# Will this change to a Trainium2 kernel pass its check?

The kernel runs 3 model parts in a row (gptneo, difft, gpt2xl) on the 8 cores of one Trainium2 chip. It is written with Tile and Bass and kept as a source tree under src/, which a build step joins into one file. The check builds it, runs it in the instruction-level simulator with the race detector on, and compares the outputs with a reference. The source before the change passes.

## The change

~~~diff
--- a/src/common/sems.py
+++ b/src/common/sems.py
@@ -6,7 +6,7 @@
     "at_pe", "at_v", "at_x",
     "ex_pe", "ex_v", "ex_a",
     "res", "res_pe", "fin",
-    "cut_pe", "cut_v", "cut_a", "tab_pe", "tab_v",
+    "cut_v", "tab_pe", "tab_v",
     "hc", "rt_v", "ds_pe", "ds_v", "ds_x", "ds_w", "dw_pe", "dw_v", "dm_a", "sg_a",
     "in_v", "in_a", "q_v", "xa_pe", "xa_v", "xa_a", "f_v", "f_a", "f_r",
     "tx0", "tx1", "txh0", "txh1", "txy", "txx",
--- a/src/difft/plan.py
+++ b/src/difft/plan.py
@@ -48,7 +48,8 @@
         *(Load("d_w" + n, getattr(m, "d_w" + n)[:], matrix(k, n), gate) for n in "qkv"), Load("d_wo", m.d_wo[:], matrix(k, "o", E), gate),
     ]
 def gate_loads(k, gate):
-    return [Load("d_gate", k.m.d_gate[:], matrix(k, "mgate"), gate), Load("d_up", k.m.d_up[:], matrix(k, "mup"), gate)]
-def down_load(k, gate):
-    return [Load("d_dn", k.m.d_dn[:], matrix(k, "mdown"), gate)]
+    return [Load("d_gate", k.m.d_gate[:], matrix(k, "mgate"), gate)]
+def ffn_loads(k, gate):
+    gate = [*gate, (k.s.ag_i1, 16)]
+    return [Load("d_up", k.m.d_up[:], matrix(k, "mup"), gate), Load("d_dn", k.m.d_dn[:], matrix(k, "mdown"), gate)]
 
--- a/src/difft/prep.py
+++ b/src/difft/prep.py
@@ -1,22 +1,23 @@
-from src.common.ctx import ACT, ALU, BF16
+from src.common.ctx import ACT, ALU, BF16, G
 from src.common.stream import landed
 from src.difft.config import CUT, E, MIX_GAIN, T
 from src.loads import J
 def cut(k, at, n):
-    m, s, dve = k.m, k.s, k.dve
+    m, s, dve, b = k.m, k.s, k.dve, n % G
     lam = m.lamc[:].rearrange("p (i j) -> p i j", j=2)
     dve.tensor_tensor(out=m.lamp[:], in0=lam[:, :, 0], in1=lam[:, :, 1], op=ALU.mult).then_inc(s.cut_v, 1)
     k.pe.wait_ge(s.cut_v, 1)
-    k.pe.matmul(k.bank[7][:, :2], m.ones[:E, :], m.lamp[:], start=True, stop=True).then_inc(s.cut_pe, 1)
-    k.act.wait_ge(s.cut_pe, 1)
-    k.act.activation(out=m.lame[:], in_=k.bank[7][:, :2], func=ACT.Exp).then_inc(s.cut_a, 1)
-    dve.wait_ge(s.cut_a, 1)
+    k.pe.wait_ge(s.gfree[b], n // G)
+    k.pe.matmul(k.bank[b][:, :2], m.ones[:E, :], m.lamp[:], start=True, stop=True).then_inc(s.gfull[b], 1)
+    k.act.wait_ge(s.gfull[b], n // G + 1)
+    k.act.activation(out=m.lame[:], in_=k.bank[b][:, :2], func=ACT.Exp).then_inc(s.gfree[b], 1)
+    dve.wait_ge(s.gfree[b], n // G + 1)
     dve.memset(m.cutv[:], 1.0).then_inc(s.cut_v, 1)
     dve.wait_ge(s.cut_v, 2)
     dve.scalar_tensor_tensor(
         out=m.cutv[:, 1:2], in0=m.lame[:, 1:2], scalar=-CUT, in1=m.lame[:, 0:1], op0=ALU.add, op1=ALU.subtract
     ).then_inc(s.cut_v, 1)
-    k.pe.wait_ge(s.cut_a, 1)
+    return n + 1
 def tables(k, at, n):
     m, s, pe, dve = k.m, k.s, k.pe, k.dve
     for name in ("cos0", "cos1", "sin0", "sin1"):
--- a/src/gpt2xl/plan.py
+++ b/src/gpt2xl/plan.py
@@ -11,12 +11,12 @@
             t[r, 2 * (A * r + i) + 1, i] = 1
         t[r, :, A] = r == 7
     return t.reshape(8 * 128, 8)
-def matrices(k, keys, qkv, out, up, down):
+def matrices(k, keys, qkv, out):
     arena.row(k, keys, ("x_k", [128, B * 2, 128], BF16))
     arena.row(k, qkv, ("x_wq", [P, C, COLS], BF16), ("x_wk", [P, C, COLS], BF16), ("x_wv", [P, C, COLS], BF16))
     arena.row(k, qkv, ("x_v", [128, B * 2, 128], BF16))
-    arena.row(k, up, ("x_up", [P, C, HID], BF16))
-    arena.row(k, down, ("x_dn", [128, M, D], BF16))
+    arena.row(k, keys, ("x_up", [P, C, HID], BF16))
+    arena.row(k, qkv, ("x_dn", [128, M, D], BF16))
     return arena.row(k, out, ("x_wo", [128, HP, D], BF16), ("yrow", [80, 2048], BF16))
 def work(k, at):
     at = arena.row(k, at, ("xo", [16, 1536], BF16))
@@ -57,9 +57,10 @@
     return cache(k, "k", k.m.x_k[:], gate)
 def value_load(k, gate):
     return cache(k, "v", k.m.x_v[:], gate)
-def up_load(k, gate):
-    return tall("x_up", k.m.x_up[:], rows(k, "up"), gate)
-def down_loads(k, gate):
+def up_load(k):
+    return tall("x_up", k.m.x_up[:], rows(k, "up"), [(k.s.xa_pe, 1)])
+def down_loads(k):
+    gate = [(k.s.xa_pe, 4)]
     down = k.ins["gpt2xl_w_down"]
     return [
         Load("x_dn", k.m.x_dn[:, : M - 1, :], down[: HID - LAST, :].rearrange("(c p) n -> p c n", p=128), gate),
--- a/src/gptneo/exchange.py
+++ b/src/gptneo/exchange.py
@@ -13,9 +13,10 @@
     m, s = k.m, k.s
     e, q = E[f"o{g}"], Q[f"o{g}"]
     x = m.res[:, :, tokens(g)]
+    if e == 0:
+        k.pe.wait_ge(s.res, 2)
+        k.dve.wait_ge(s.res, 2)
     ps = own.fold(k, e, (getattr(s, f"a2a_o{g}"), exchange.SENDERS), [m.recv[:, t, :] for t in GROUPS[g]], m.sel16, 128, C, A)
-    if e == 0:
-        k.dve.wait_ge(s.res, 2)
     own.add(k, e, x, ps, x)
     own.sums(k, e, q, x, 128, C, mean=True)
 def attn_norm(k, at, n, g, load):
--- a/src/layout.py
+++ b/src/layout.py
@@ -45,7 +45,7 @@
     qkv = dplan.attention(k, front)
     first = qkv + 24576
     ends = [dplan.first(k, first) - up, dplan.gates(k, up) - down, dplan.work(k, down) - end]
-    ends.append(xplan.matrices(k, front, qkv, first, up, gather) - up)
+    ends.append(xplan.matrices(k, front, qkv, first) - up)
     ends.append(xplan.work(k, down + 12800) - end)
     print("layout", end, k.nc.sbuf_usable_end - k.base - end, ends)
     assert max(ends) <= 0
--- a/src/schedule.py
+++ b/src/schedule.py
@@ -54,23 +54,25 @@
         if t == 2:
             for i in range(1, 7):
                 steps.insert(2 * i, (consts.vectors, i))
-            steps += [(consts.settle,), (dprep.cut,)]
+            steps.append((consts.settle,))
         if t == 3:
             steps.insert(3, (own_in.load, 0))
             steps.insert(8, (own_in.load, 1))
         steps = [s for s in steps if len(s) == 1 or s[0] is consts.vectors or 0 <= s[1] < neo.T]
+        if t == 3:
+            steps.insert(10, (exchange.attn_fold, 0))
         if t == 4:
-            steps.insert(0, (exchange.attn_fold, 0))
-            steps.insert(5, (exchange.attn_norm, 0, False))
+            steps = [
+                (qkv.queries, 4), (exchange.attn_norm, 0, False), (qkv.keys, 4), (attn.scores, 3), (qkv.values, 4), (attn.weights, 3), (attn.mix, 3), (oproj.tile, 3)
+            ]
         n = go(k, at, n, *steps)
     return n
 def feed(k, at, n):
     up, down = (lambda g, j: (ffn.up, g, j)), (lambda g, u: (ffn.down, g, u))
     n = go(
-        k, at, n, (attn.scores, 4), (attn.weights, 4), (attn.mix, 4), up(0, 0), (oproj.tile, 4), (load, dplan.attention_loads, ("o", 4)),
-        (load, xplan.qkv_loads, ("o", 4)), up(0, 1), up(0, 2), (exchange.attn_fold, 1), up(0, 3),
-        (exchange.attn_norm, 1, True), down(0, 0), down(0, 1), (exchange.attn_fold, 2), down(0, 2), down(0, 3), (exchange.attn_norm, 2, True),
-        *(down(0, u) for u in range(4, 8)),
+        k, at, n, (attn.scores, 4), (dprep.cut,), up(0, 0), (attn.weights, 4), up(0, 1), (attn.mix, 4), up(0, 2), (oproj.tile, 4),
+        (load, dplan.attention_loads, ("o", 4)), (load, xplan.qkv_loads, ("o", 4)), (exchange.attn_fold, 1), up(0, 3), (exchange.attn_norm, 1, True),
+        down(0, 0), down(0, 1), down(0, 2), (exchange.attn_fold, 2), down(0, 3), down(0, 4), (exchange.attn_norm, 2, True), *(down(0, u) for u in range(5, 8)),
     )
     n = go(
         k, at, n, *(up(1, j) for j in range(4)), (dex.enter_fold, 0), down(1, 0), (dex.enter_norm, 0, True), *(down(1, u) for u in range(1, 4)),
@@ -81,7 +83,7 @@
         k, at, n, (dqkv.heads, 0, q), (dqkv.heads, 0, kk), (dqkv.turn, 0, q), (dqkv.values, 0), (dqkv.turn, 0, kk), up(2, 0), (own.fetch,),
         (dattn.scores, 0), (dattn.weights, 0), up(2, 1), (dattn.turn, 0), up(2, 2), (own.fetch,), (dattn.mix, 0), up(2, 3),
         (load, dplan.gate_loads, ("up", 2)), (dattn.out, 0), down(2, 0), (doproj.tile, 0), (dex.enter_fold, 1), down(2, 1),
-        (dex.enter_norm, 1, True), down(2, 2), down(2, 3), (load, dplan.down_load, ("dn", 2)), (load, xplan.out_load, ("do", 0)),
+        (dex.enter_norm, 1, True), down(2, 2), down(2, 3), (load, dplan.ffn_loads, ("dn", 2)), (load, xplan.out_load, ("do", 0)),
     )
 def difft(k, at, n):
     q, kk = 0, 1
@@ -96,16 +98,13 @@
         k, at, n, (dqkv.heads, 2, q), (dqkv.heads, 2, kk), (dqkv.turn, 2, q), (dqkv.values, 2), (dqkv.turn, 2, kk), (dex.fold_out, 0), (xenter.send,),
         (dattn.scores, 3), (rows.publish, 0, k.m.y0T[:], E["d2"], k.y0s[:, :, :]), (dattn.weights, 3), (dattn.turn, 3), (dattn.mix, 3),
         (dex.attn_fold, 1), (dattn.out, 3), (doproj.tile, 3), (load, xplan.key_load, ("do", 3)), (dex.attn_norm, 1, False), (xenter.norm, False),
-        (xenter.pick,), (xqkv.project,), (load, xplan.value_load, ("xq",)), (dex.attn_fold, 2), (dex.attn_norm, 2, False),
-        *((xkeys.turn, u) for u in range(12)),
+        (xenter.pick,), (xqkv.project,), (load, xplan.value_load, ("xq",)), (dex.attn_fold, 2), (dex.attn_norm, 2, False), *(up(1, c) for c in range(4)),
     )
-    n = go(
-        k, at, n, up(1, 0), (xattn.scores,), up(1, 1), (xattn.softmax,), up(1, 2), up(1, 3), (xattn.mix,), down(1, 0), (xblocks.oproj,),
-        (rows.arrived, 0), down(1, 1), down(1, 2), (xex.attn_out,), *(down(1, u) for u in range(3, 6)), *(up(2, c) for c in range(4)),
-    )
-    end = [(k.s.gfree[at["gu", 2, 3] % G], at["gu", 2, 3] // G + 1)]
+    keys = lambda first: [(xkeys.turn, u) for u in range(first, first + 4)]
     return go(
-        k, at, n, (load, lambda k: xplan.up_load(k, end)), (dex.fold_out, 1), down(2, 0), down(2, 1), down(2, 2), (load, xplan.down_loads, ("gd", 2)),
+        k, at, n, *keys(0), down(1, 0), down(1, 1), *keys(4), down(1, 2), down(1, 3), *keys(8), down(1, 4), (xattn.scores,), (load, xplan.up_load),
+        down(1, 5), (xattn.softmax,), up(2, 0), up(2, 1), (own.fetch,), (xattn.mix,), (load, xplan.down_loads), up(2, 2), (xblocks.oproj,), up(2, 3),
+        (rows.arrived, 0), (dex.fold_out, 1), down(2, 0), (xex.attn_out,), down(2, 1), down(2, 2),
     )
 def gpt2xl(k, at, n):
     go(
~~~

## Review

The diff moves x_up to the row at keys and x_dn to the row at qkv, and drops the arguments up and gather of xplan.matrices in src/layout.py. The question for this read of src/layout.py is which offsets keys, qkv, first and up take, and which other tiles are placed over the same bytes.

~~~text
$ cat -n src/layout.py | sed -n '1,60p'
1	from src.common import arena, consts, sems
2	from src.common.ctx import BF16, F32
3	from src.difft import config as dif
4	from src.difft import plan as dplan
5	from src.gpt2xl import config as xl
6	from src.gpt2xl import plan as xplan
7	from src.gptneo import config as neo
8	from src.gptneo import plan as nplan
9	def take(k):
10	    sems.take(k)
11	    place(k)
12	    arena.banks(k)
13	    consts.views(k)
14	def place(k):
15	    k.base = (k.nc.sbuf_usable_end - k.nc.sbuf_bytes_remaining + 31) // 32 * 32
16	    part = arena.row(
17	        k, 0,
18	        ("cb", [128, consts.COLS], BF16), ("ident", [128, 128], F32), ("hsel", [128, 2], F32), ("ones", [128, 128], F32), ("eps", [128, 1], F32),
19	        ("vc1", [128, neo.VECS], F32), ("vc2", [128, dif.VECS], F32), ("vc3", [xl.P, xl.VECS], F32), ("vc4", [128, xl.VECS4], F32), ("vc5", [xl.LAST, 1], F32),
20	        ("lamc", [dif.E, 4], F32), ("lamp", [dif.E, 2], F32), ("lame", [128, 2], F32), ("cutv", [128, 2], F32),
21	        ("x_core", [128, 8], F32), ("selown", [128, xl.A], BF16), ("x3", [128, xl.D], BF16),
22	        ("ex_sq", [128, 512], F32), ("ex_ta", [128, 512], F32), ("ex_st", [128, 64], F32), ("ex_mm", [128, 64], F32),
23	        ("ex_var", [128, 32], F32), ("ex_ln", [128, 32], F32), ("ex_rs", [128, 32], F32), ("hown0", [128, 512], BF16), ("hown1", [128, 512], BF16),
24	        ("res", [128, neo.C, neo.T * neo.A], F32), ("y0T", [128, neo.C, neo.T * neo.A], BF16),
25	    )
26	    recv = arena.row(k, part, ("part0", [128, 2, 2048], BF16), ("part1", [128, 2, 2048], BF16))
27	    arena.row(k, part, ("cst", [128, consts.COLS], F32), ("vrow0", [32, 128], BF16))
28	    arena.row(
29	        k, recv + 16384,
30	        ("vrow1", [neo.VECS - 32, 128], BF16), ("vrow2", [dif.VECS, 128], BF16), ("lamr", [4, dif.E], BF16),
31	        ("vrow3", [xl.VECS, xl.P], BF16), ("vrow4", [xl.VECS4, 128], BF16), ("vrow5", [1, xl.LAST], BF16),
32	    )
33	    gather = arena.row(k, recv, ("recv", [128, 5, 2048], BF16))
34	    arena.row(k, recv + 1024, ("d_recv", [128, 5, dif.D], BF16))
35	    arena.row(k, recv + 16384, ("x_recv", [xl.B, xl.D], BF16))
36	    front = arena.row(
37	        k, gather, ("hT0", [128, 8, 16, 32], BF16), ("hT1", [128, 8, 16, 32], BF16), ("hT2", [128, 8, 16, 16], BF16), ("hid", [128, 8, 2, 128], BF16)
38	    )
39	    arena.row(k, gather + 12288, ("xrow", [80, 2048], BF16))
40	    arena.row(k, gather + 4096, ("d_h0", [128, 8, 12, 16], BF16))
41	    arena.row(k, gather + 8192, ("d_h1", [128, 8, 12, 32], BF16))
42	    arena.row(k, gather + 16384, ("d_h2", [128, 8, 12, 16], BF16))
43	    up = nplan.front(k, front)
44	    down, end = nplan.ffn(k, up, up + 32768)
45	    qkv = dplan.attention(k, front)
46	    first = qkv + 24576
47	    ends = [dplan.first(k, first) - up, dplan.gates(k, up) - down, dplan.work(k, down) - end]
48	    ends.append(xplan.matrices(k, front, qkv, first, up, gather) - up)
49	    ends.append(xplan.work(k, down + 12800) - end)
50	    print("layout", end, k.nc.sbuf_usable_end - k.base - end, ends)
51	    assert max(ends) <= 0
~~~

Line 48 passes front as keys and qkv as qkv, so x_up now begins with x_k at front and x_dn begins with x_wq and x_v at qkv; lines 45 and 47 place further difft tiles. The question for src/difft/plan.py is where d_up and d_dn lie among those tiles.

~~~text
$ cat -n src/difft/plan.py | sed -n '1,56p'
1	from src.common import arena
2	from src.common.ctx import BF16, F32
3	from src.common.stream import Load
4	from src.difft.config import C, D, E, H, M, T, V
5	def attention(k, at):
6	    return arena.row(
7	        k, at,
8	        ("d_wq", [128, C, H * E], BF16), ("d_wk", [128, C, H * E], BF16), ("d_wv", [128, C, V], BF16), ("d_wo", [E, H, D], BF16),
9	        ("cs", [E, 2, T * 128], BF16), ("d_k", [E, H, T * 128], BF16), ("d_v", [128, T, V], BF16),
10	        ("ghb", [128, V], F32), ("csr", [128, 2, T, 2, 48], BF16), ("ghr", [128, V], BF16),
11	    )
12	def first(k, at):
13	    return arena.row(
14	        k, at,
15	        ("hc_0", [128, C, 1, 128], BF16), ("d_q_0", [E, H, 128], BF16), ("qb_0", [E, 2, H, 128], BF16), ("rt1_0", [E, 256], F32), ("rt2_0", [E, 256], F32),
16	        ("d_p_0", [128, H, 128], BF16), ("d_pT_0", [128, 1, 128], BF16), ("d_sq_0", [128, V], BF16), ("d_mix_0", [128, V], BF16), ("d_mixT_0", [E, H, 128], BF16),
17	        ("d_st_0", [128, 16], F32),
18	    )
19	def gates(k, at):
20	    return arena.row(
21	        k, at,
22	        ("d_gate", [128, C, M * 128], BF16), ("d_up", [128, C, M * 128], BF16), ("sg0", [128, 256], F32), ("sg1", [128, 256], F32),
23	        ("y1T", [128, C, T * 16], BF16), ("rt1_1", [E, 512], F32), ("rt2_1", [E, 512], F32),
24	    )
25	def work(k, at):
26	    return arena.row(
27	        k, at,
28	        ("d_dn", [128, M, D], BF16), ("hc_1", [128, C, 2, 128], BF16), ("d_q_1", [E, H, T * 128], BF16), ("qb_1", [E, 2, H, 256], BF16),
29	        ("d_p_1", [128, H, 512], BF16), ("d_p_2", [128, H, 512], BF16), ("d_pT_1", [128, T, 128], BF16), ("d_sq_1", [128, V], BF16),
30	        ("d_mix_1", [128, V], BF16), ("d_mix_2", [128, V], BF16), ("d_mixT_1", [E, H, 128], BF16), ("d_mixT_2", [E, H, 128], BF16),
31	        ("d_st_1", [128, 16], F32), ("d_st_2", [128, 16], F32),
32	    )
33	def single(k, name, i):
34	    return getattr(k.m, f"{name}_{min(i, 1)}")
35	def double(k, name, i):
36	    return getattr(k.m, f"{name}_{2 - i % 2 if i else 0}")
37	def small(k):
38	    i, m = k.ins, k.m
39	    row = lambda name, at: Load("d_" + name, m.vrow2[at : at + C, :], i["difft_" + name].rearrange("(c p) -> c p", p=128))
40	    return [row("g_a", 0), row("g_m", C), Load("lam", m.lamr[:], i["difft_lam"][:, :])]
41	def matrix(k, name, p=128):
42	    return k.ins["difft_w_" + name].rearrange("(c p) n -> p c n", p=p)
43	def attention_loads(k, gate):
44	    i, m = k.ins, k.m
45	    turn = lambda name, j, half: Load(f"{name}{half}", m.csr[:, j, :, half, :], i["difft_" + name].rearrange("(t p) f -> p t f", p=128), gate)
46	    return [
47	        turn("cos", 0, 0), turn("cos", 0, 1), turn("sin", 1, 0), turn("sin", 1, 1), Load("g_h", m.ghr[:], i["difft_g_h"][:].partition_broadcast(128), gate),
48	        *(Load("d_w" + n, getattr(m, "d_w" + n)[:], matrix(k, n), gate) for n in "qkv"), Load("d_wo", m.d_wo[:], matrix(k, "o", E), gate),
49	    ]
50	def gate_loads(k, gate):
51	    return [Load("d_gate", k.m.d_gate[:], matrix(k, "mgate"), gate), Load("d_up", k.m.d_up[:], matrix(k, "mup"), gate)]
52	def down_load(k, gate):
53	    return [Load("d_dn", k.m.d_dn[:], matrix(k, "mdown"), gate)]
~~~

The hunk in src/gpt2xl/plan.py changes the rows of x_up and x_dn and gives their loads the gates xa_pe at 1 and xa_pe at 4. The question for this file is which sizes x_k, x_v, x_wq, x_up, x_dn and the work tiles have, and how tall and cache build the loads.

~~~text
$ cat -n src/gpt2xl/plan.py | sed -n '1,72p'
1	import numpy as np
2	from concourse import bass
3	from src.common import arena
4	from src.common.ctx import BF16, F32
5	from src.common.stream import Load
6	from src.gpt2xl.config import A, B, C, COLS, D, E, H, HID, HP, LAST, M, P, STEP, VECS4
7	def core_table():
8	    t = np.zeros((8, 128, 8), np.float32)
9	    for r in range(8):
10	        for i in range(A):
11	            t[r, 2 * (A * r + i) + 1, i] = 1
12	        t[r, :, A] = r == 7
13	    return t.reshape(8 * 128, 8)
14	def matrices(k, keys, qkv, out, up, down):
15	    arena.row(k, keys, ("x_k", [128, B * 2, 128], BF16))
16	    arena.row(k, qkv, ("x_wq", [P, C, COLS], BF16), ("x_wk", [P, C, COLS], BF16), ("x_wv", [P, C, COLS], BF16))
17	    arena.row(k, qkv, ("x_v", [128, B * 2, 128], BF16))
18	    arena.row(k, up, ("x_up", [P, C, HID], BF16))
19	    arena.row(k, down, ("x_dn", [128, M, D], BF16))
20	    return arena.row(k, out, ("x_wo", [128, HP, D], BF16), ("yrow", [80, 2048], BF16))
21	def work(k, at):
22	    at = arena.row(k, at, ("xo", [16, 1536], BF16))
23	    arena.row(k, at, ("ptd", [128, B, 4, H], BF16))
24	    return arena.row(
25	        k, at,
26	        ("x_ta", [128, 8, B], F32), ("x3n", [128, D], BF16), ("x_h", [P, C, B], BF16), ("x_bn", [128, 4, 6], F32), ("x_mv", [128, 2], F32),
27	        ("x_ln", [128, 1], F32), ("x_rs", [128, 1], F32), ("x_own", [P, C, A], F32), ("x_qkv", [128, 6, B], F32),
28	        ("qd", [128, B, H, 2], BF16), ("kd", [128, HP, B], F32), ("x_s", [128, 4, B], F32), ("x_p", [B, 4, H, 32], BF16),
29	        ("x_psx", [B, H, E], BF16), ("x_x", [128, H, B], BF16), ("x_mx", [B, H], F32), ("x_m2", [B, H], F32), ("x_nm", [B, H], F32),
30	        ("x_r", [B, H], F32), ("x_t", [B, H], F32), ("x_es", [B, H], F32), ("x_den", [B, H], F32), ("x_ri", [B, H], F32),
31	        ("x_psf", [B, H], F32), ("x_tv", [128, HP * B], F32), ("x_mix", [128, HP, B], BF16), ("x_h2", [P, 8, C, A], BF16),
32	        ("x_pre", [128, M, B], F32), ("x_hid", [128, M, B], BF16), ("y2T", [P, C, A], BF16),
33	    )
34	def small(k):
35	    i, m = k.ins, k.m
36	    vec = lambda v: i["gpt2xl_" + v]
37	    own = lambda v: vec(v)[bass.ds(k.pid * STEP, COLS)].rearrange("(c p) -> c p", p=128)
38	    return [
39	        Load("x_core", m.x_core[:], k.nc.inline_tensor(core_table(), name="core_table")[bass.ds(k.pid * 128, 128), :]),
40	        *(Load("x_" + v, m.vrow3[j * C : j * C + C, :], vec(v).rearrange("(c p) -> c p", p=P)) for j, v in enumerate(("g_a", "b_a", "b_o", "g_m", "b_m", "b_down"))),
41	        *(Load("x_" + v, m.vrow4[2 * j : 2 * j + 2, :], own(v)) for j, v in enumerate(("b_q", "b_k", "b_v"))),
42	        Load("x_b_up", m.vrow4[6:VECS4, :], vec("b_up")[: HID - LAST].rearrange("(c p) -> c p", p=128)),
43	        Load("x_b_last", m.vrow5[:], vec("b_up")[HID - LAST :].rearrange("(c p) -> c p", c=1)),
44	    ]
45	def cache(k, name, dst, gate):
46	    src = k.ins[f"gpt2xl_{name}_past"][:, bass.ds(k.pid * 3, H), :, :].rearrange("b h (t u) e -> (h t) b (u e)", u=4)
47	    return [Load(f"x_{name}", dst.rearrange("p (b u) e -> p b (u e)", u=2), src, gate)]
48	def tall(name, dst, src, gate):
49	    return [Load(name, dst[:96], src[:96], gate), Load(name + "_4", dst[96:], src[96:], gate)]
50	def rows(k, name):
51	    return k.ins["gpt2xl_w_" + name].rearrange("(c p) n -> p c n", p=P)
52	def qkv_loads(k, gate):
53	    return [ld for n in "qkv" for ld in tall("x_w" + n, getattr(k.m, "x_w" + n)[:], rows(k, n)[:, :, bass.ds(k.pid * STEP, COLS)], gate)]
54	def out_load(k, gate):
55	    return [Load("x_wo", k.m.x_wo[:], k.ins["gpt2xl_w_o"][bass.ds(k.pid * STEP, COLS), :].rearrange("(c p) n -> p c n", p=128), gate)]
56	def key_load(k, gate):
57	    return cache(k, "k", k.m.x_k[:], gate)
58	def value_load(k, gate):
59	    return cache(k, "v", k.m.x_v[:], gate)
60	def up_load(k, gate):
61	    return tall("x_up", k.m.x_up[:], rows(k, "up"), gate)
62	def down_loads(k, gate):
63	    down = k.ins["gpt2xl_w_down"]
64	    return [
65	        Load("x_dn", k.m.x_dn[:, : M - 1, :], down[: HID - LAST, :].rearrange("(c p) n -> p c n", p=128), gate),
66	        Load("x_dl", k.m.x_dn[:LAST, M - 1, :], down[HID - LAST :, :], gate),
67	    ]
~~~

Those lines showed the tiles, with x_up still at up and x_dn at down; by the diff x_up comes to share front with x_k, and x_dn to share qkv with x_wq, x_wk, x_wv and x_v. The numeric sizes need the constants. The question for src/schedule.py is how the phases of the hunks are ordered, and where own.fetch and xex steps follow.

~~~text
$ cat -n src/schedule.py | sed -n '42,121p'
42	    k.pid = k.sp.partition_id()
43	    stream.issue(k, J, rest(dplan.small(k) + xplan.small(k)))
44	    k.act.preload_act_table_set(own.TABLE)
45	    consts.fill(k)
46	    n = go(k, at, 0, (norm_in.stats, 0))
47	    consts.build(k)
48	    n = go(k, at, n, (norm_in.scale, 0), (norm_in.turn, 0, 0), (norm_in.turn, 0, 1))
49	    for t in range(neo.T):
50	        steps = [
51	            (norm_in.stats, t + 1), (qkv.queries, t), (attn.scores, t - 1), (norm_in.scale, t + 1), (qkv.keys, t), (norm_in.turn, t + 1, 0),
52	            (attn.weights, t - 1), (qkv.values, t), (attn.mix, t - 1), (norm_in.turn, t + 1, 1), (oproj.tile, t - 1),
53	        ]
54	        if t == 2:
55	            for i in range(1, 7):
56	                steps.insert(2 * i, (consts.vectors, i))
57	            steps += [(consts.settle,), (dprep.cut,)]
58	        if t == 3:
59	            steps.insert(3, (own_in.load, 0))
60	            steps.insert(8, (own_in.load, 1))
61	        steps = [s for s in steps if len(s) == 1 or s[0] is consts.vectors or 0 <= s[1] < neo.T]
62	        if t == 4:
63	            steps.insert(0, (exchange.attn_fold, 0))
64	            steps.insert(5, (exchange.attn_norm, 0, False))
65	        n = go(k, at, n, *steps)
66	    return n
67	def feed(k, at, n):
68	    up, down = (lambda g, j: (ffn.up, g, j)), (lambda g, u: (ffn.down, g, u))
69	    n = go(
70	        k, at, n, (attn.scores, 4), (attn.weights, 4), (attn.mix, 4), up(0, 0), (oproj.tile, 4), (load, dplan.attention_loads, ("o", 4)),
71	        (load, xplan.qkv_loads, ("o", 4)), up(0, 1), up(0, 2), (exchange.attn_fold, 1), up(0, 3),
72	        (exchange.attn_norm, 1, True), down(0, 0), down(0, 1), (exchange.attn_fold, 2), down(0, 2), down(0, 3), (exchange.attn_norm, 2, True),
73	        *(down(0, u) for u in range(4, 8)),
74	    )
75	    n = go(
76	        k, at, n, *(up(1, j) for j in range(4)), (dex.enter_fold, 0), down(1, 0), (dex.enter_norm, 0, True), *(down(1, u) for u in range(1, 4)),
77	        (dprep.tables,), *(down(1, u) for u in range(4, 8)),
78	    )
79	    q, kk = 0, 1
80	    return go(
81	        k, at, n, (dqkv.heads, 0, q), (dqkv.heads, 0, kk), (dqkv.turn, 0, q), (dqkv.values, 0), (dqkv.turn, 0, kk), up(2, 0), (own.fetch,),
82	        (dattn.scores, 0), (dattn.weights, 0), up(2, 1), (dattn.turn, 0), up(2, 2), (own.fetch,), (dattn.mix, 0), up(2, 3),
83	        (load, dplan.gate_loads, ("up", 2)), (dattn.out, 0), down(2, 0), (doproj.tile, 0), (dex.enter_fold, 1), down(2, 1),
84	        (dex.enter_norm, 1, True), down(2, 2), down(2, 3), (load, dplan.down_load, ("dn", 2)), (load, xplan.out_load, ("do", 0)),
85	    )
86	def difft(k, at, n):
87	    q, kk = 0, 1
88	    up, down = (lambda g, c: (dffn.up, g, c)), (lambda g, u: (dffn.down, g, u))
89	    n = go(
90	        k, at, n, (dex.attn_fold, 0), (dex.attn_norm, 0, True), (dqkv.heads, 1, q), (dqkv.heads, 1, kk), (dqkv.turn, 1, q), (dex.enter_fold, 2),
91	        (dqkv.values, 1), (dqkv.turn, 1, kk), (dex.enter_norm, 2, False), (dattn.scores, 1), up(0, 0), (dattn.weights, 1), (dattn.turn, 1),
92	        (own.fetch,), (dattn.scores, 2), up(0, 1), (own.fetch,), (dattn.mix, 1), (dattn.weights, 2), up(0, 2), (dattn.out, 1), (doproj.tile, 1),
93	        (dattn.turn, 2), up(0, 3), (own.fetch,), (dattn.mix, 2), down(0, 0), down(0, 1), down(0, 2), (dattn.out, 2), (doproj.tile, 2),
94	    )
95	    n = go(
96	        k, at, n, (dqkv.heads, 2, q), (dqkv.heads, 2, kk), (dqkv.turn, 2, q), (dqkv.values, 2), (dqkv.turn, 2, kk), (dex.fold_out, 0), (xenter.send,),
97	        (dattn.scores, 3), (rows.publish, 0, k.m.y0T[:], E["d2"], k.y0s[:, :, :]), (dattn.weights, 3), (dattn.turn, 3), (dattn.mix, 3),
98	        (dex.attn_fold, 1), (dattn.out, 3), (doproj.tile, 3), (load, xplan.key_load, ("do", 3)), (dex.attn_norm, 1, False), (xenter.norm, False),
99	        (xenter.pick,), (xqkv.project,), (load, xplan.value_load, ("xq",)), (dex.attn_fold, 2), (dex.attn_norm, 2, False),
100	        *((xkeys.turn, u) for u in range(12)),
101	    )
102	    n = go(
103	        k, at, n, up(1, 0), (xattn.scores,), up(1, 1), (xattn.softmax,), up(1, 2), up(1, 3), (xattn.mix,), down(1, 0), (xblocks.oproj,),
104	        (rows.arrived, 0), down(1, 1), down(1, 2), (xex.attn_out,), *(down(1, u) for u in range(3, 6)), *(up(2, c) for c in range(4)),
105	    )
106	    end = [(k.s.gfree[at["gu", 2, 3] % G], at["gu", 2, 3] // G + 1)]
107	    return go(
108	        k, at, n, (load, lambda k: xplan.up_load(k, end)), (dex.fold_out, 1), down(2, 0), down(2, 1), down(2, 2), (load, xplan.down_loads, ("gd", 2)),
109	    )
110	def gpt2xl(k, at, n):
111	    go(
112	        k, at, n, (xblocks.up,), (dex.fold_out, 2), (rows.publish, 1, k.m.y1T[:], E["e2"], k.y1s[:, :, :]), (xblocks.down,), (rows.arrived, 1),
113	        (xex.fold_out,), (rows.publish, 2, k.m.y2T[:], E["x1"], k.y2s[:, :, :]), (rows.arrived, 2),
114	    )
~~~

Those lines did show the order: line 104 has xex.attn_out before the dex.fold_out 1 of line 108, and the diff swaps them. What load gates and own.fetch do is not shown there. The hazard is an exchange order fixed elsewhere; this grep asks where E, Q and own.fetch are defined, and which steps use them in src/.

~~~text
$ grep -rnE '^E, Q|^(E|Q|ORDER) ?=|import.*\bE, Q|\bE\[|\bQ\[|def fetch|def load|own\.(fold|fetch)|xa_pe|xa_v\b|xa_a\b' src
src/gptneo/own_in.py:5:def load(k, at, n, half):
src/gptneo/plan.py:20:def loads(k, consts):
src/gptneo/ffn.py:44:    part, after = exchange.buffer(k, E[f"d{g}"])[0], exchange.free(k, E[f"d{g}"])
src/gptneo/ffn.py:58:        send(k, g, E[f"d{g}"], n, getattr(s, f"a2a_d{g}"))
src/gptneo/exchange.py:4:from src.order import E, Q
src/gptneo/exchange.py:14:    e, q = E[f"o{g}"], Q[f"o{g}"]
src/gptneo/exchange.py:16:    ps = own.fold(k, e, (getattr(s, f"a2a_o{g}"), exchange.SENDERS), [m.recv[:, t, :] for t in GROUPS[g]], m.sel16, 128, C, A)
src/gptneo/exchange.py:23:    e, q = E[f"o{g}"], Q[f"o{g}"]
src/gptneo/out.py:7:    e = E[f"d{g}"]
src/gptneo/out.py:9:    ps = own.fold(k, e, (getattr(s, f"a2a_d{g}"), exchange.SENDERS), [m.recv[:, t, :] for t in GROUPS[g]], m.sel16, 128, C, A)
src/gptneo/oproj.py:11:    part = exchange.buffer(k, E[f"o{g}"])[0][:, t - GROUPS[g][0], :]
src/gptneo/oproj.py:12:    after = exchange.free(k, E[f"o{g}"])
src/gptneo/oproj.py:26:        send(k, g, E[f"o{g}"], n + 3, getattr(s, f"a2a_o{g}"))
src/schedule.py:37:def load(k, at, n, make, *slots):
src/schedule.py:81:        k, at, n, (dqkv.heads, 0, q), (dqkv.heads, 0, kk), (dqkv.turn, 0, q), (dqkv.values, 0), (dqkv.turn, 0, kk), up(2, 0), (own.fetch,),
src/schedule.py:82:        (dattn.scores, 0), (dattn.weights, 0), up(2, 1), (dattn.turn, 0), up(2, 2), (own.fetch,), (dattn.mix, 0), up(2, 3),
src/schedule.py:92:        (own.fetch,), (dattn.scores, 2), up(0, 1), (own.fetch,), (dattn.mix, 1), (dattn.weights, 2), up(0, 2), (dattn.out, 1), (doproj.tile, 1),
src/schedule.py:93:        (dattn.turn, 2), up(0, 3), (own.fetch,), (dattn.mix, 2), down(0, 0), down(0, 1), down(0, 2), (dattn.out, 2), (doproj.tile, 2),
src/schedule.py:97:        (dattn.scores, 3), (rows.publish, 0, k.m.y0T[:], E["d2"], k.y0s[:, :, :]), (dattn.weights, 3), (dattn.turn, 3), (dattn.mix, 3),
src/schedule.py:112:        k, at, n, (xblocks.up,), (dex.fold_out, 2), (rows.publish, 1, k.m.y1T[:], E["e2"], k.y1s[:, :, :]), (xblocks.down,), (rows.arrived, 1),
src/schedule.py:113:        (xex.fold_out,), (rows.publish, 2, k.m.y2T[:], E["x1"], k.y2s[:, :, :]), (rows.arrived, 2),
src/common/consts.py:23:def loads(k):
src/common/own.py:4:def fetch(k, at, n):
src/common/sems.py:11:    "in_v", "in_a", "q_v", "xa_pe", "xa_v", "xa_a", "f_v", "f_a", "f_r",
src/order.py:2:E = {name: i for i, name in enumerate(ROWS)}
src/order.py:3:Q = {name: i for i, name in enumerate(r for r in ROWS if r[0] != "e" and r != "x1")}
src/difft/ffn.py:44:    part, after = exchange.buffer(k, E[f"e{g}"])[0], exchange.free(k, E[f"e{g}"])
src/difft/ffn.py:57:        send(k, g, E[f"e{g}"], n, getattr(s, f"a2a_e{g}"))
src/difft/exchange.py:4:from src.order import E, Q
src/difft/exchange.py:17:    e, q, w = E[name], Q[name], x.shape[2]
src/difft/exchange.py:25:    own.sums(k, E[f"d{g}"], Q[f"d{g}"], k.m.y0T[:, :C, tokens(g)], 128, C, mean=False)
src/difft/exchange.py:30:    e, tok = E[f"p{g}"], tokens(g)
src/difft/exchange.py:32:    ps = own.fold(k, e, (getattr(s, f"a2a_p{g}"), exchange.SENDERS), recv(k, g), m.sel16, 128, C, A)
src/difft/exchange.py:34:    own.sums(k, e, Q[f"p{g}"], x, 128, C, mean=False)
src/difft/exchange.py:39:    e = E[f"e{g}"]
src/difft/exchange.py:41:    ps = own.fold(k, e, (getattr(s, f"a2a_e{g}"), exchange.SENDERS), recv(k, g), m.sel16, 128, C, A, alone=True)
src/difft/oproj.py:12:    part = exchange.buffer(k, E[f"p{g}"])[0][:, i - GROUPS[g][0], :]
src/difft/oproj.py:13:    after = exchange.free(k, E[f"p{g}"])
src/difft/oproj.py:27:        send(k, g, E[f"p{g}"], n + 2, getattr(s, f"a2a_p{g}"))
src/build.py:158:def load(name):
(97 lines in all)
~~~

The grep showed E and Q numbered from ROWS at src/order.py:2-3, fetch at src/common/own.py:4 and load at src/schedule.py:37; at 40 of 97 lines it never reached xa_pe outside the list of names. This grep asks what order ROWS states, who increments xa_pe and ag_i1, who waits on res, and what sizes the configs give.

~~~text
$ grep -rnE '^ROWS|s\.xa_pe|"xa_pe|ag_i1|ag_i\{|"ag_|^(HID|COLS|LAST|P|C|D|M|HP|B|A|V|H|E|T|G)(,| =)|s\.res\b|cut_(pe|a)\b' src
src/gptneo/own_in.py:11:        pe.wait_ge(s.res, 1)
src/gptneo/own_in.py:19:    dve.tensor_tensor(out=m.res[:, half * 8 : half * 8 + 8, :], in0=ps, in1=bias, op=ALU.add).then_inc(s.res, 1)
src/gptneo/config.py:2:T, D, C = 5, 2048, 16
src/gptneo/config.py:3:H, E = 2, 128
src/gptneo/config.py:4:M = 8
src/gptneo/config.py:5:A = 16
src/gptneo/ffn.py:16:        pe.wait_ge(getattr(s, f"ag_h{g}"), 16)
src/gptneo/exchange.py:18:        k.dve.wait_ge(s.res, 2)
src/gptneo/exchange.py:30:    k.dve.tensor_tensor(out=x, in0=x, in1=bias, op=ALU.add).then_inc(s.res, 1)
src/gptneo/exchange.py:32:    exchange.gather(k, h[:, : C * w], hT(k, g).rearrange("p r c t -> p r (c t)"), getattr(s, f"ag_h{g}"), sent)
src/gptneo/out.py:10:    k.dve.wait_ge(s.res, 3 + g)
src/common/ctx.py:9:G = 4
src/common/sems.py:9:    "cut_pe", "cut_v", "cut_a", "tab_pe", "tab_v",
src/common/sems.py:11:    "in_v", "in_a", "q_v", "xa_pe", "xa_v", "xa_a", "f_v", "f_a", "f_r",
src/common/sems.py:16:    "a2a_o0", "a2a_o1", "a2a_o2", "ag_h0", "ag_h1", "ag_h2", "a2a_d0", "a2a_d1", "a2a_d2",
src/common/sems.py:17:    "ag_i0", "ag_i1", "ag_i2", "a2a_p0", "a2a_p1", "a2a_p2", "ag_f0", "ag_f1", "ag_f2", "a2a_e0", "a2a_e1", "a2a_e2",
src/common/sems.py:18:    "ag_x", "a2a_x0", "ag_g", "a2a_x1",
src/order.py:1:ROWS = ("o0", "o1", "o2", "d0", "d1", "p0", "d2", "e0", "p1", "p2", "x0", "e1", "e2", "x1")
src/order.py:2:E = {name: i for i, name in enumerate(ROWS)}
src/difft/config.py:2:T, D, C = 4, 1536, 12
src/difft/config.py:3:H, E, V = 2, 96, 192
src/difft/config.py:4:M = 4
src/difft/config.py:5:A = 16
src/difft/ffn.py:16:        pe.wait_ge(getattr(s, f"ag_f{g}"), 16)
src/difft/exchange.py:27:    normed(k, g, f"d{g}", k.m.y0T[:, :C, tokens(g)], G_A, getattr(k.s, f"ag_i{g}"), load)
src/difft/exchange.py:36:    normed(k, g, f"p{g}", k.m.res[:, :C, tokens(g)], G_M, getattr(k.s, f"ag_f{g}"), load)
src/difft/qkv.py:15:    pe.wait_ge(getattr(s, f"ag_i{g}"), 16)
src/difft/qkv.py:39:    pool.wait_ge(getattr(s, f"ag_i{g}"), 16)
src/difft/prep.py:10:    k.pe.matmul(k.bank[7][:, :2], m.ones[:E, :], m.lamp[:], start=True, stop=True).then_inc(s.cut_pe, 1)
src/difft/prep.py:11:    k.act.wait_ge(s.cut_pe, 1)
src/difft/prep.py:12:    k.act.activation(out=m.lame[:], in_=k.bank[7][:, :2], func=ACT.Exp).then_inc(s.cut_a, 1)
src/difft/prep.py:13:    dve.wait_ge(s.cut_a, 1)
src/difft/prep.py:19:    k.pe.wait_ge(s.cut_a, 1)
src/gpt2xl/config.py:2:B, D, P, C = 48, 1600, 100, 16
src/gpt2xl/config.py:3:H, E, HP = 4, 64, 2
src/gpt2xl/config.py:4:COLS, STEP = H * E, 3 * E
src/gpt2xl/config.py:6:HID, M = 800, 7
src/gpt2xl/config.py:7:LAST = HID - 128 * (M - 1)
src/gpt2xl/config.py:8:A = 6
src/gpt2xl/attn.py:18:    last.then_inc(s.xa_pe, 1)
(49 lines in all)
~~~

ROWS numbers x0 as 10 and e1 as 11; dex.fold_out 1 uses e1, so the change issues 11 ahead of xex.attn_out if that uses x0. xa_pe is incremented at src/gpt2xl/attn.py:18. The question for src/common/own.py, where fold was named, is which counts fold, add and sums wait for and increment by event number.

~~~text
$ cat -n src/common/own.py | sed -n '1,62p'
1	from src.common.ctx import ACT, ALU, AX
2	PE, DVE, NORM = 2, 10, 3
3	TABLE = "natural_log_exp_and_others"
4	def fetch(k, at, n):
5	    k.act.preload_act_table_set(TABLE)
6	def buffer(k, q):
7	    h, sent = ((k.m.hown0, k.s.txh0), (k.m.hown1, k.s.txh1))[q % 2]
8	    if q >= 2:
9	        k.dve.wait_ge(sent, 16 * (q // 2))
10	    return h, sent
11	def fold(k, e, rx, parts, sel, p, chunks, a, alone=False):
12	    pe, s = k.pe, k.s
13	    pe.wait_ge(*rx)
14	    if e:
15	        pe.wait_ge(s.ex_v, DVE * e - 3)
16	    n = len(parts)
17	    out = k.bank[7][:p, : chunks * n * a].rearrange("p (c t) -> p c t", c=chunks)
18	    for t, rows in enumerate(parts):
19	        for c in range(chunks):
20	            last = pe.matmul(out[:, c, t * a : t * a + a], rows[:, c * p : c * p + p], sel, start=True, stop=True)
21	    last.then_inc(s.ex_pe, PE if alone else 1)
22	    return out
23	def add(k, e, out, psum, res, alone=False):
24	    k.dve.wait_ge(k.s.ex_pe, PE * e + 1)
25	    k.dve.tensor_tensor(out=out, in0=res, in1=psum, op=ALU.add).then_inc(k.s.ex_v, DVE if alone else 1)
26	def sums(k, e, q, x, p, chunks, mean):
27	    s, act, dve, m = k.s, k.act, k.dve, k.m
28	    n = x.shape[2]
29	    sq = m.ex_sq[:p, : chunks * n].rearrange("p (c t) -> p c t", c=chunks)
30	    act.wait_ge(s.ex_v, DVE * e + 1)
31	    act.activation(out=sq, in_=x, func=ACT.Square).then_inc(s.ex_a, 1)
32	    dve.wait_ge(s.ex_v, DVE * e + 1)
33	    if mean:
34	        dve.tensor_reduce(out=m.ex_st[:p, :n], in_=x.rearrange("p c t -> p t c"), axis=AX.X, op=ALU.add)
35	    dve.wait_ge(s.ex_a, NORM * q + 1)
36	    dve.tensor_reduce(out=m.ex_st[:p, n : 2 * n], in_=sq.rearrange("p c t -> p t c"), axis=AX.X, op=ALU.add).then_inc(s.ex_v, 1)
37	def rstd(k, e, q, n, p, width, mean, load):
38	    s, act, dve, pe, m = k.s, k.act, k.dve, k.pe, k.m
39	    pe.wait_ge(s.ex_v, DVE * e + 2)
40	    lo = 0 if mean else n
41	    pe.matmul(k.bank[7][:p, lo : 2 * n], m.ones[:p, :p], m.ex_st[:p, lo : 2 * n], start=True, stop=True).then_inc(s.ex_pe, 1)
42	    if load:
43	        act.preload_act_table_set(TABLE)
44	    if mean:
45	        dve.wait_ge(s.ex_pe, PE * e + 2)
46	        dve.tensor_scalar(out=m.ex_mm[:p, : 2 * n], in0=k.bank[7][:p, : 2 * n], scalar1=1.0 / width, scalar2=None, op0=ALU.mult).then_inc(s.ex_v, 1)
47	        dve.wait_ge(s.ex_v, DVE * e + 3)
48	        dve.tensor_tensor(out=m.ex_var[:p, :n], in0=m.ex_mm[:p, :n], in1=m.ex_mm[:p, :n], op=ALU.mult).then_inc(s.ex_v, 1)
49	        dve.wait_ge(s.ex_v, DVE * e + 4)
50	        dve.tensor_tensor(out=m.ex_var[:p, :n], in0=m.ex_mm[:p, n : 2 * n], in1=m.ex_var[:p, :n], op=ALU.subtract).then_inc(s.ex_v, 1)
51	        act.wait_ge(s.ex_v, DVE * e + 5)
52	        src, scale = m.ex_var[:p, :n], 1.0
53	    else:
54	        act.wait_ge(s.ex_pe, PE * e + 2)
55	        src, scale = k.bank[7][:p, n : 2 * n], 1.0 / width
56	    act.activation(out=m.ex_ln[:p, :n], in_=src, func=ACT.Ln, scale=scale, bias=m.eps[:p, 0:1]).then_inc(s.ex_a, 1)
57	    act.wait_ge(s.ex_a, NORM * q + 2)
58	    act.activation(out=m.ex_rs[:p, :n], in_=m.ex_ln[:p, :n], func=ACT.Exp, scale=-0.5).then_inc(s.ex_a, 1)
59	def apply(k, e, q, h, x, p, chunks, gain, bias=None, mean=False):
60	    s, dve, m = k.s, k.dve, k.m
61	    n = x.shape[2]
62	    shape = [p, chunks, n]
~~~

The lines showed the counts: fold on PE waits for ex_v at DVE * e - 3 (line 15, DVE 10 at line 2), so event 11 needs 107, and event 10 adds only after its own PE fold. Whether dex.fold_out 1 passes e 11 into this wait, and what it increments, is the question for src/difft/exchange.py.

~~~text
$ cat -n src/difft/exchange.py | sed -n '1,48p'
1	from src.common import exchange, own, rows
2	from src.difft.config import A, C, D, G_A, G_M, GROUPS
3	from src.gptneo import out as neo_out
4	from src.order import E, Q
5	def tokens(g):
6	    return slice((GROUPS[g][0] + 1) * A, (GROUPS[g][-1] + 2) * A)
7	def hT(k, g):
8	    return (k.m.d_h0, k.m.d_h1, k.m.d_h2)[g][:]
9	def recv(k, g):
10	    return [k.m.d_recv[:, i + 1, :] for i in GROUPS[g]]
11	def send(k, g, x, n, rx):
12	    rows.complete(k.pool, k, n)
13	    src, read = exchange.buffer(k, x)
14	    t0, nt = GROUPS[g][0] + 1, len(GROUPS[g])
15	    exchange.scatter_rows(k, src[:, :nt, :D], k.m.d_recv[:, t0 : t0 + nt, :], rx, read, A)
16	def normed(k, g, name, x, gain, rx, load):
17	    e, q, w = E[name], Q[name], x.shape[2]
18	    own.rstd(k, e, q, w, 128, D, False, load)
19	    h, sent = own.buffer(k, q)
20	    own.apply(k, e, q, h[:, : C * w].rearrange("p (c t) -> p c t", c=C), x, 128, C, k.m.vc2[:, gain : gain + C])
21	    k.pool.wait_ge(k.s.ex_v, own.DVE * (e + 1))
22	    exchange.gather(k, h[:, : C * w], hT(k, g).rearrange("p r c t -> p r (c t)"), rx, sent)
23	def enter_fold(k, at, n, g):
24	    neo_out.fold(k, g)
25	    own.sums(k, E[f"d{g}"], Q[f"d{g}"], k.m.y0T[:, :C, tokens(g)], 128, C, mean=False)
26	def enter_norm(k, at, n, g, load):
27	    normed(k, g, f"d{g}", k.m.y0T[:, :C, tokens(g)], G_A, getattr(k.s, f"ag_i{g}"), load)
28	def attn_fold(k, at, n, g):
29	    m, s = k.m, k.s
30	    e, tok = E[f"p{g}"], tokens(g)
31	    x = m.res[:, :C, tok]
32	    ps = own.fold(k, e, (getattr(s, f"a2a_p{g}"), exchange.SENDERS), recv(k, g), m.sel16, 128, C, A)
33	    own.add(k, e, x, ps, m.y0T[:, :C, tok])
34	    own.sums(k, e, Q[f"p{g}"], x, 128, C, mean=False)
35	def attn_norm(k, at, n, g, load):
36	    normed(k, g, f"p{g}", k.m.res[:, :C, tokens(g)], G_M, getattr(k.s, f"ag_f{g}"), load)
37	def fold_out(k, at, n, g):
38	    m, s = k.m, k.s
39	    e = E[f"e{g}"]
40	    t0, t1 = GROUPS[g][0] * A, (GROUPS[g][-1] + 1) * A
41	    ps = own.fold(k, e, (getattr(s, f"a2a_e{g}"), exchange.SENDERS), recv(k, g), m.sel16, 128, C, A, alone=True)
42	    own.add(k, e, m.y1T[:, :, t0:t1], ps, m.res[:, :C, tokens(g)], alone=True)
~~~

With dex.fold_out taking E of e1 confirmed by src/difft/exchange.py:39-41, the other side is xex.attn_out, which the diff now places behind it. The question for src/gpt2xl/exchange.py is whether attn_out is event x0, and which engine and count its own fold and add wait for.

~~~text
$ cat -n src/gpt2xl/exchange.py | sed -n '1,48p'
1	from src.common import exchange, own
2	from src.common.ctx import ALU
3	from src.gpt2xl.config import A, B_DOWN, B_M, C, D, G_M, P
4	from src.order import E, Q
5	def attn_out(k, at, n):
6	    m, s = k.m, k.s
7	    e, q, x = E["x0"], Q["x0"], m.x_own[:]
8	    ps = own.fold(k, e, (s.a2a_x0, exchange.SENDERS), [m.x_recv[:]], m.sel6, P, C, A)
9	    own.add(k, e, x, ps, x)
10	    own.sums(k, e, q, x, P, C, mean=True)
11	    own.rstd(k, e, q, A, P, D, True, False)
12	    h, sent = own.buffer(k, q)
13	    own.apply(k, e, q, h[:P, : C * A].rearrange("p (c t) -> p c t", c=C), x, P, C, m.vc3[:, G_M : G_M + C], m.vc3[:, B_M : B_M + C], mean=True)
14	    bias = m.vc3[:, B_DOWN : B_DOWN + C].unsqueeze(2).to_broadcast([P, C, A])
15	    k.dve.tensor_tensor(out=x, in0=x, in1=bias, op=ALU.add).then_inc(s.f_r, 1)
16	    k.pool.wait_ge(s.ex_v, own.DVE * (e + 1))
17	    exchange.gather(k, h[:P, : C * A], m.x_h2[:].rearrange("p r c t -> p r (c t)"), s.ag_g, sent)
18	def fold_out(k, at, n):
19	    m, s = k.m, k.s
20	    e = E["x1"]
21	    ps = own.fold(k, e, (s.a2a_x1, exchange.SENDERS), [m.x_recv[:]], m.sel6, P, C, A, alone=True)
22	    k.dve.wait_ge(s.f_r, 1)
23	    own.add(k, e, m.y2T[:], ps, m.x_own[:], alone=True)
~~~

attn_out is event x0 and folds on PE first (src/gpt2xl/exchange.py:7-8); fold_out of difft passes e1 (src/difft/exchange.py:39-41), so the swap looks like PE waiting on its own later matmul. The question for src/schedule.py, where load was named, is whether go emits steps in list order and whether load accepts no slots.

~~~text
$ cat -n src/schedule.py | sed -n '1,41p'
1	from src import layout, sections
2	from src.common import consts, own, rows, stream
3	from src.common.ctx import G
4	from src.difft import attn as dattn
5	from src.difft import exchange as dex
6	from src.difft import ffn as dffn
7	from src.difft import oproj as doproj
8	from src.difft import plan as dplan
9	from src.difft import prep as dprep
10	from src.difft import qkv as dqkv
11	from src.gpt2xl import attn as xattn
12	from src.gpt2xl import blocks as xblocks
13	from src.gpt2xl import enter as xenter
14	from src.gpt2xl import exchange as xex
15	from src.gpt2xl import keys as xkeys
16	from src.gpt2xl import plan as xplan
17	from src.gpt2xl import qkv as xqkv
18	from src.gptneo import attn, exchange, ffn, norm_in, oproj, own_in, plan, qkv
19	from src.gptneo import config as neo
20	from src.loads import J
21	from src.order import E
22	def run(k):
23	    layout.take(k)
24	    with sections.section(k):
25	        at = {}
26	        n = front(k, at)
27	        n = feed(k, at, n)
28	        n = difft(k, at, n)
29	        gpt2xl(k, at, n)
30	        sections.finish(k)
31	    sections.store(k)
32	def go(k, at, n, *steps):
33	    for step, *args in steps:
34	        after = step(k, at, n, *args)
35	        n = n if after is None else after
36	    return n
37	def load(k, at, n, make, *slots):
38	    stream.issue(k, J, make(k, *([(k.s.gfull[at[j] % G], at[j] // G + 1)] for j in slots)))
39	def front(k, at):
40	    first, rest = plan.loads(k, consts.loads(k))
41	    stream.issue(k, J, first)
~~~

go calls each step in list order, and load passes make only k when no slot is given, so up_load and down_loads take the right arguments. The open points are whether any other instruction adds to ex_v, which could lift it to 107 early, and who waits on xa_pe; this grep asks for the users of both.

~~~text
$ grep -rnE 'ex_v\b|xa_pe|NORM \* |PE \* ' src
src/gptneo/exchange.py:31:    k.pool.wait_ge(s.ex_v, own.DVE * (e + 1))
src/common/rows.py:40:    n = turn(k, n, yT, (k.s.ex_v, 10 * (e + 1)), k.m.yrow[:], [(k.s.txy, exchange.READ * i)] if i else [])
src/common/own.py:15:        pe.wait_ge(s.ex_v, DVE * e - 3)
src/common/own.py:24:    k.dve.wait_ge(k.s.ex_pe, PE * e + 1)
src/common/own.py:25:    k.dve.tensor_tensor(out=out, in0=res, in1=psum, op=ALU.add).then_inc(k.s.ex_v, DVE if alone else 1)
src/common/own.py:30:    act.wait_ge(s.ex_v, DVE * e + 1)
src/common/own.py:32:    dve.wait_ge(s.ex_v, DVE * e + 1)
src/common/own.py:35:    dve.wait_ge(s.ex_a, NORM * q + 1)
src/common/own.py:36:    dve.tensor_reduce(out=m.ex_st[:p, n : 2 * n], in_=sq.rearrange("p c t -> p t c"), axis=AX.X, op=ALU.add).then_inc(s.ex_v, 1)
src/common/own.py:39:    pe.wait_ge(s.ex_v, DVE * e + 2)
src/common/own.py:45:        dve.wait_ge(s.ex_pe, PE * e + 2)
src/common/own.py:46:        dve.tensor_scalar(out=m.ex_mm[:p, : 2 * n], in0=k.bank[7][:p, : 2 * n], scalar1=1.0 / width, scalar2=None, op0=ALU.mult).then_inc(s.ex_v, 1)
src/common/own.py:47:        dve.wait_ge(s.ex_v, DVE * e + 3)
src/common/own.py:48:        dve.tensor_tensor(out=m.ex_var[:p, :n], in0=m.ex_mm[:p, :n], in1=m.ex_mm[:p, :n], op=ALU.mult).then_inc(s.ex_v, 1)
src/common/own.py:49:        dve.wait_ge(s.ex_v, DVE * e + 4)
src/common/own.py:50:        dve.tensor_tensor(out=m.ex_var[:p, :n], in0=m.ex_mm[:p, n : 2 * n], in1=m.ex_var[:p, :n], op=ALU.subtract).then_inc(s.ex_v, 1)
src/common/own.py:51:        act.wait_ge(s.ex_v, DVE * e + 5)
src/common/own.py:54:        act.wait_ge(s.ex_pe, PE * e + 2)
src/common/own.py:57:    act.wait_ge(s.ex_a, NORM * q + 2)
src/common/own.py:68:        dve.tensor_tensor(out=ta, in0=x, in1=over_c(m.ex_mm[:p, :n]), op=ALU.subtract).then_inc(s.ex_v, 1)
src/common/own.py:69:        dve.wait_ge(s.ex_v, DVE * e + 6)
src/common/own.py:70:        dve.wait_ge(s.ex_a, NORM * q + 3)
src/common/own.py:71:        dve.tensor_tensor(out=tb, in0=ta, in1=over_c(m.ex_rs[:p, :n]), op=ALU.mult).then_inc(s.ex_v, 1)
src/common/own.py:72:        dve.wait_ge(s.ex_v, DVE * e + 7)
src/common/own.py:73:        dve.tensor_tensor(out=ta, in0=tb, in1=over_t(gain), op=ALU.mult).then_inc(s.ex_v, 1)
src/common/own.py:74:        dve.wait_ge(s.ex_v, DVE * e + 8)
src/common/own.py:75:        dve.tensor_tensor(out=h, in0=ta, in1=over_t(bias), op=ALU.add).then_inc(s.ex_v, 2)
src/common/own.py:77:        dve.wait_ge(s.ex_a, NORM * q + 3)
src/common/own.py:78:        dve.tensor_tensor(out=ta, in0=x, in1=over_c(m.ex_rs[:p, :n]), op=ALU.mult).then_inc(s.ex_v, 5)
src/common/own.py:79:        dve.wait_ge(s.ex_v, DVE * e + 7)
src/common/own.py:80:        dve.tensor_tensor(out=h, in0=ta, in1=over_t(gain), op=ALU.mult).then_inc(s.ex_v, 3)
src/common/sems.py:7:    "ex_pe", "ex_v", "ex_a",
src/common/sems.py:11:    "in_v", "in_a", "q_v", "xa_pe", "xa_v", "xa_a", "f_v", "f_a", "f_r",
src/difft/exchange.py:21:    k.pool.wait_ge(k.s.ex_v, own.DVE * (e + 1))
src/gpt2xl/attn.py:18:    last.then_inc(s.xa_pe, 1)
src/gpt2xl/attn.py:20:        eng.wait_ge(s.xa_pe, 1)
src/gpt2xl/attn.py:34:    last.then_inc(s.xa_pe, 1)
src/gpt2xl/attn.py:39:    dve.wait_ge(s.xa_pe, 2)
src/gpt2xl/attn.py:74:    last.then_inc(s.xa_pe, 1)
src/gpt2xl/attn.py:76:        eng.wait_ge(s.xa_pe, 3)
(46 lines in all)
~~~

The grep showed ex_v raised in src/common/own.py at lines 25 to 80, and waited on in rows.py:40, so 107 is beyond the events before x0. For memory, xa_pe is raised at lines 18, 34 and 74 of src/gpt2xl/attn.py; the question there is which reads of x_k lie before count 1.

~~~text
$ cat -n src/gpt2xl/attn.py | sed -n '5,84p'
5	from src.loads import J
6	def heads(k, h):
7	    return k.act.copy if h < 2 else k.dve.tensor_copy
8	def scores(k, at, n):
9	    m, s, pe, dve = k.m, k.s, k.pe, k.dve
10	    dve.wait_ge(s.in_v, 6)
11	    dve.memset(m.ptd[:], 0.0).then_inc(s.xa_v, 1)
12	    pe.wait_ge(s.q_v, 6)
13	    for u in (at["keys", SLOTS - 2], at["keys", SLOTS - 1]):
14	        pe.wait_ge(s.gfree[u % G], u // G + 1)
15	    for sp in range(2):
16	        for b in range(B):
17	            last = pe.matmul(k.bank[4 + sp][:, b * 8 : b * 8 + 8], m.x_k[:, b * 2 + sp, :], m.qd[:, b, :, :], start=True, stop=True)
18	    last.then_inc(s.xa_pe, 1)
19	    for eng in (k.act, dve):
20	        eng.wait_ge(s.xa_pe, 1)
21	    for h in range(H):
22	        q = slice(32 * h, 32 * h + 32)
23	        for sp in range(2):
24	            src = k.bank[4 + sp][q, : B * 8].rearrange("p (b h u) -> p h u b", h=H, u=2)[:, h]
25	            last = heads(k, h)(out=m.x_s[q, 2 * sp : 2 * sp + 2, :], in_=src)
26	        if h % 2:
27	            last.then_inc((s.xa_a, s.xa_v)[h // 2], 1)
28	    pe.wait_ge(s.xa_v, 2)
29	    pe.wait_ge(s.xa_a, 1)
30	    for u in range(4):
31	        pe.transpose(k.bank[6][:B, u * S : u * S + S], m.x_s[:, u, :], m.ident[:])
32	    for hp in range(HP):
33	        last = pe.matmul(k.bank[4][:B, hp * 2 : hp * 2 + 2], m.kd[:, hp, :], m.hsel[:], start=True, stop=True)
34	    last.then_inc(s.xa_pe, 1)
35	def softmax(k, at, n):
36	    m, s, act, dve = k.m, k.s, k.act, k.dve
37	    past = k.bank[6][:B, :].rearrange("b (u h t) -> b h u t", u=4, h=H)
38	    me = k.bank[4][:B, :H]
39	    dve.wait_ge(s.xa_pe, 2)
40	    dve.tensor_reduce(out=m.x_mx[:], in_=past, axis=AX.XY, op=ALU.max).then_inc(s.xa_v, 1)
41	    dve.wait_ge(s.xa_v, 3)
42	    dve.tensor_tensor(out=m.x_m2[:], in0=m.x_mx[:], in1=me, op=ALU.max).then_inc(s.xa_v, 1)
43	    dve.wait_ge(s.xa_v, 4)
44	    dve.tensor_scalar(out=m.x_nm[:], in0=m.x_m2[:], scalar1=-SCALE, scalar2=None, op0=ALU.mult).then_inc(s.xa_v, 1)
45	    dve.wait_ge(s.xa_v, 5)
46	    dve.scalar_tensor_tensor(out=m.x_t[:], in0=me, scalar=SCALE, in1=m.x_nm[:], op0=ALU.mult, op1=ALU.add).then_inc(s.xa_v, 1)
47	    act.wait_ge(s.xa_v, 5)
48	    for h in range(H):
49	        last = act.activation(
50	            out=m.x_p[:, :, h, :], in_=past[:, h], func=ACT.Exp, scale=SCALE, bias=m.x_nm[:, h : h + 1], accum_out=m.x_r[:, h : h + 1]
51	        )
52	    last.then_inc(s.xa_a, 1)
53	    act.wait_ge(s.xa_v, 6)
54	    act.activation(out=m.x_es[:], in_=m.x_t[:], func=ACT.Exp).then_inc(s.xa_a, 1)
55	    dve.wait_ge(s.xa_a, 3)
56	    dve.tensor_tensor(out=m.x_den[:], in0=m.x_r[:], in1=m.x_es[:], op=ALU.add).then_inc(s.xa_v, 1)
57	    dve.wait_ge(s.xa_v, 7)
58	    dve.reciprocal(out=m.x_ri[:], in_=m.x_den[:]).then_inc(s.xa_v, 1)
59	    dve.wait_ge(s.xa_v, 8)
60	    ri = m.x_ri[:].unsqueeze(1).unsqueeze(3).to_broadcast([B, 4, H, 32])
61	    dve.tensor_tensor(out=m.x_p[:], in0=m.x_p[:], in1=ri, op=ALU.mult).then_inc(s.xa_v, 1)
62	    dve.tensor_tensor(out=m.x_psf[:], in0=m.x_es[:], in1=m.x_ri[:], op=ALU.mult).then_inc(s.xa_v, 1)
63	    dve.wait_ge(s.xa_v, 10)
64	    dve.tensor_copy(out=m.x_psx[:], in_=m.x_psf[:].unsqueeze(2).to_broadcast([B, H, E])).then_inc(s.xa_v, 1)
65	def mix(k, at, n):
66	    m, s, pe, act, dve = k.m, k.s, k.pe, k.act, k.dve
67	    pT = k.bank[5][:].bitcast(BF16)
68	    pe.wait_ge(s.xa_v, 9)
69	    for u in range(4):
70	        pe.transpose(pT[:, u * B : u * B + B], m.x_p[:, u].rearrange("b h t -> b (h t)"), m.identb[:B, :B])
71	    pe.wait_ge(s.xa_v, 11)
72	    for hp in range(HP):
73	        last = pe.transpose(pT[:, (4 + hp) * B : (5 + hp) * B], m.x_psx[:, 2 * hp : 2 * hp + 2, :].rearrange("b h e -> b (h e)"), m.identb[:B, :B])
74	    last.then_inc(s.xa_pe, 1)
75	    for eng in (act, dve):
76	        eng.wait_ge(s.xa_pe, 3)
77	    for h in range(H):
78	        q = slice(32 * h, 32 * h + 32)
79	        last = heads(k, h)(out=m.ptd[q, :, :, h].rearrange("p b u -> p u b"), in_=pT[q, : 4 * B].rearrange("p (u b) -> p u b", u=4))
80	        if h % 2:
81	            last.then_inc((s.xa_a, s.xa_v)[h // 2], 1)
82	    dve.wait_ge(s.xa_a, 4)
83	    dve.tensor_tensor(
84	        out=m.x_tv[:], in0=pT[:, 4 * B : 6 * B], in1=m.x_qkv[:, 2 * HP :, :].rearrange("p g b -> p (g b)"), op=ALU.mult
~~~

The lines showed the x_k reads at line 17, ahead of the xa_pe increment of line 18, so gate 1 covers x_k; lines 5 to 84 did not show the fourth xa_pe increment or any read of x_v, so gate 4 stays open. The remaining question is what the check reports for a PE fold of e1 queued ahead of that of x0.

## Verdict

1. The change re-orders folds and loads, overlays x_up on x_k and x_dn on x_v, and moves cut to a rotating bank.
2. Before, src/schedule.py:104 put xex.attn_out ahead of (dex.fold_out, 1) at line 108. This matched src/order.py:1, where x0 is number 10 and e1 is 11. The diff puts (dex.fold_out, 1) and down(2, 0) ahead of xex.attn_out, and order.py stays as it was. go (src/schedule.py:32-36) calls steps in list order.
3. The fold for e1 makes PE wait for ex_v at 10 * 11 - 3 = 107 (src/common/own.py:15). Events 0 to 9 supply 10 * 10 = 100. Counts 101 to 110 belong to x0, but its add at own.py:24-25 needs the PE matmul of x0's fold (src/gpt2xl/exchange.py:8), queued on PE behind that wait. DVE likewise stands in the add of e1 at PE * 11 + 1. This heaviest risk fires: a cycle of waits.
4. Memory: x_up is 16 * 800 * 2 = 25600 bytes per partition on x_k; the x_k reads at src/gpt2xl/attn.py:17 precede xa_pe 1 at line 18. Its other neighbours, and x_dn at xa_pe 4, stay open, as that increment was not read.
5. cut_pe and cut_a were used in src/difft/prep.py, which the diff rewrites. The gfree and gfull counts of cut, the ag_i1 gate, and the attn_fold 0 move stay open, weighed lighter than step 3.

Forecast: deadlock.

## The check

~~~text
tile_stack_gptneo_difft_gpt2xl.py: 40 modules, 1718 lines
 I-4699:  PE Matmult out=[dt.float32@bank7_set+128:[[512, 128], [1, 16]]] in=[dt.bfloat16@timed out=[dt.float32@bank1_set+192:[[512, 128], [1, 48]]] in=[dt.bfloat16@timed_kernel/x_h2_249_set+60:[[768, 100], [96, 8], [1, 6]], dt.bfloat16@timed_kernel/x_up_217_set+8512:[[12800, 100], [1, 128]]] start_tensor_calc=False stop_tensor_calc=False tile_size=(128, 128) tile_position=(0, 0)  layer=timed_kernel
E   concourse.bass_interp.DeadlockException: Deadlock detected!
Core 4 deadlocked waiting for Sem109 (ex_v), sem=100 is_ge 110 in I-4545
Core 4 deadlocked waiting for Sem109 (ex_v), sem=100 is_ge 107 in I-4461
Core 4 deadlocked waiting for Sem175 (gfull2), sem=39 is_ge 40 in I-4495
Core 4 deadlocked waiting for Sem108 (ex_pe), sem=20 is_ge 23 in I-4485
Core 4 deadlocked waiting for Sem143 (y1), sem=0 is_ge 1 in I-4853
(cores stuck: [0, 1, 2, 3, 4, 5, 6, 7]; every core's waits and its program are in check.log)
1 failed
~~~

## Finding the cause

The run names I-4461 waiting for ex_v 107 with ex_v at 100, which are the counts of the e1 fold, so the swap against ROWS is the cause. A renumbering of ROWS would also change the send buffers, so this grep asks which lines use exchange.buffer, exchange.free, x0 and the tx counts in src/.

~~~text
$ grep -rnE 'def (buffer|free)|exchange\.(buffer|free)|"x0"|a2a_x0|\btx[01]\b|READ\b|SENDERS|\bROWS\b' src
src/gptneo/ffn.py:44:    part, after = exchange.buffer(k, E[f"d{g}"])[0], exchange.free(k, E[f"d{g}"])
src/gptneo/exchange.py:9:    src, read = exchange.buffer(k, x)
src/gptneo/exchange.py:19:    ps = own.fold(k, e, (getattr(s, f"a2a_o{g}"), exchange.SENDERS), [m.recv[:, t, :] for t in GROUPS[g]], m.sel16, 128, C, A)
src/gptneo/out.py:9:    ps = own.fold(k, e, (getattr(s, f"a2a_d{g}"), exchange.SENDERS), [m.recv[:, t, :] for t in GROUPS[g]], m.sel16, 128, C, A)
src/gptneo/oproj.py:11:    part = exchange.buffer(k, E[f"o{g}"])[0][:, t - GROUPS[g][0], :]
src/gptneo/oproj.py:12:    after = exchange.free(k, E[f"o{g}"])
src/sections.py:13:    for sem, uses in ((s.tx0, 7), (s.tx1, 7), (s.txh0, 5), (s.txh1, 5), (s.txy, 3), (s.txx, 1)):
src/common/rows.py:40:    n = turn(k, n, yT, (k.s.ex_v, 10 * (e + 1)), k.m.yrow[:], [(k.s.txy, exchange.READ * i)] if i else [])
src/common/rows.py:45:    k.pool.wait_ge(getattr(k.s, f"rx_y{i}"), exchange.SENDERS)
src/common/own.py:6:def buffer(k, q):
src/common/exchange.py:1:SENDERS, READ = 16, 16
src/common/exchange.py:2:def buffer(k, x):
src/common/exchange.py:3:    return ((k.m.part0, k.s.tx0), (k.m.part1, k.s.tx1))[x % 2]
src/common/exchange.py:4:def free(k, x):
src/common/exchange.py:5:    return [(buffer(k, x)[1], READ * (x // 2))] if x >= 2 else []
src/common/sems.py:12:    "tx0", "tx1", "txh0", "txh1", "txy", "txx",
src/common/sems.py:18:    "ag_x", "a2a_x0", "ag_g", "a2a_x1",
src/order.py:1:ROWS = ("o0", "o1", "o2", "d0", "d1", "p0", "d2", "e0", "p1", "p2", "x0", "e1", "e2", "x1")
src/order.py:2:E = {name: i for i, name in enumerate(ROWS)}
src/order.py:3:Q = {name: i for i, name in enumerate(r for r in ROWS if r[0] != "e" and r != "x1")}
src/difft/ffn.py:44:    part, after = exchange.buffer(k, E[f"e{g}"])[0], exchange.free(k, E[f"e{g}"])
src/difft/exchange.py:13:    src, read = exchange.buffer(k, x)
src/difft/exchange.py:32:    ps = own.fold(k, e, (getattr(s, f"a2a_p{g}"), exchange.SENDERS), recv(k, g), m.sel16, 128, C, A)
src/difft/exchange.py:41:    ps = own.fold(k, e, (getattr(s, f"a2a_e{g}"), exchange.SENDERS), recv(k, g), m.sel16, 128, C, A, alone=True)
src/difft/oproj.py:12:    part = exchange.buffer(k, E[f"p{g}"])[0][:, i - GROUPS[g][0], :]
src/difft/oproj.py:13:    after = exchange.free(k, E[f"p{g}"])
src/loads.py:2:    "x0", "cst", "g_a", "b_a", "wq", "x1", "wk", "wv", "own0", "own1", "own2", "own3", "own4", "b_o", "g_m", "b_m", "b_down", "b_up",
src/gpt2xl/enter.py:14:    dve.wait_ge(s.ag_x, exchange.SENDERS)
src/gpt2xl/exchange.py:7:    e, q, x = E["x0"], Q["x0"], m.x_own[:]
src/gpt2xl/exchange.py:8:    ps = own.fold(k, e, (s.a2a_x0, exchange.SENDERS), [m.x_recv[:]], m.sel6, P, C, A)
src/gpt2xl/exchange.py:21:    ps = own.fold(k, e, (s.a2a_x1, exchange.SENDERS), [m.x_recv[:]], m.sel6, P, C, A, alone=True)
src/gpt2xl/blocks.py:9:    part, after = exchange.buffer(k, x)[0][:B, 0, :D], exchange.free(k, x)
src/gpt2xl/blocks.py:19:    exchange.scatter_rows(k, part, k.m.x_recv[:], rx, exchange.buffer(k, x)[1], A)
src/gpt2xl/blocks.py:24:    return partial(k, n, [k.m.x_mix[:, hp, :] for hp in range(HP)], [k.m.x_wo[:, hp, :] for hp in range(HP)], E["x0"], k.s.a2a_x0)
~~~

Buffers alternate by E parity and free counts E // 2 sends (src/common/exchange.py:2-5), so ROWS should follow the send order too; e1 is sent from down 1, 5 and x0 from oproj behind it. A hazard left open is gate xa_pe 4, so this read asks where the fourth increment stands against the reads of x_v.

~~~text
$ cat -n src/gpt2xl/attn.py | sed -n '82,120p'
82	    dve.wait_ge(s.xa_a, 4)
83	    dve.tensor_tensor(
84	        out=m.x_tv[:], in0=pT[:, 4 * B : 6 * B], in1=m.x_qkv[:, 2 * HP :, :].rearrange("p g b -> p (g b)"), op=ALU.mult
85	    ).then_inc(s.xa_v, 1)
86	    landed(pe, k, J["x_v"])
87	    pe.wait_ge(s.xa_a, 4)
88	    pe.wait_ge(s.xa_v, 12)
89	    for b in range(B):
90	        for sp in range(2):
91	            rhs = m.ptd[:, b, 2 * sp : 2 * sp + 2, :]
92	            last = pe.matmul(k.bank[4][:, b * 8 : b * 8 + 8], m.x_v[:, b * 2 + sp, :], rhs, start=sp == 0, stop=sp == 1)
93	    last.then_inc(s.xa_pe, 1)
94	    for half, (eng, copy, sem) in enumerate(((act, act.copy, s.xa_a), (dve, dve.tensor_copy, s.xa_v))):
95	        q = slice(E * half, E * half + E)
96	        eng.wait_ge(s.xa_pe, 4)
97	        copy(out=m.x_x[q, :, :], in_=k.bank[4][q, : B * 8].rearrange("p (b u h) -> p u h b", u=2, h=H)[:, half]).then_inc(sem, 1)
98	    pe.wait_ge(s.xa_a, 5)
99	    pe.wait_ge(s.xa_v, 14)
100	    for half in range(2):
101	        last = pe.matmul(k.bank[6][:, : HP * B], m.sumsel[half], m.x_x[:, half::2, :], start=half == 0, stop=half == 1)
102	    last.then_inc(s.xa_pe, 1)
103	    dve.wait_ge(s.xa_pe, 5)
104	    dve.tensor_tensor(out=m.x_mix[:].rearrange("p g b -> p (g b)"), in0=k.bank[6][:, : HP * B], in1=m.x_tv[:], op=ALU.add).then_inc(s.xa_v, 1)
105	    dve.wait_ge(s.xa_v, 15)
106	    dve.tensor_scalar(
107	        out=m.x_mix[E:, HP - 1, :], in0=m.x_mix[E:, HP - 1, :], scalar1=m.x_core[E:, 6:7], scalar2=None, op0=ALU.mult
108	    ).then_inc(s.xa_v, 1)
~~~

Beside gate xa_pe 4 stands the send of e1, which src/difft/ffn.py:57 makes. The question for that file is at which unit of down the send of e1 happens, so that its place against the x0 send in the new step list is certain.

~~~text
$ cat -n src/difft/ffn.py | sed -n '36,60p'
36	        out=m.hid[:, c2, :nt, :].rearrange("p t (r a) -> p r t a", a=A), in0=sg[:, :w].rearrange("p (r t a) -> p r t a", r=8, a=A),
37	        in1=k.bank[b][:, w : 2 * w].rearrange("p (r t a) -> p r t a", r=8, a=A), op=ALU.mult,
38	    ).then_inc(s.gfree[b], 1)
39	    return n + 1
40	def down(k, at, n, g, u):
41	    m, s, pe = k.m, k.s, k.pe
42	    i, cb = u // 3, u % 3
43	    nup = at["gu", g, M - 1]
44	    part, after = exchange.buffer(k, E[f"e{g}"])[0], exchange.free(k, E[f"e{g}"])
45	    b = n % G
46	    if i == 0 and cb == 0:
47	        pe.wait_ge(s.gfree[nup % G], nup // G + 1)
48	        if g == 0:
49	            landed(pe, k, J["d_dn"])
50	    pe.wait_ge(s.gfree[b], n // G)
51	    for c in range(M):
52	        last = pe.matmul(k.bank[b][:], m.hid[:, c, i, :], m.d_dn[:, c, cb * 512 : cb * 512 + 512], start=c == 0, stop=c == M - 1)
53	    last.then_inc(s.gfull[b], 1)
54	    rows.evacuate(k, n, part[:, i, cb * 512 : cb * 512 + 512], 512, after)
55	    at["gd", g] = n
56	    if u == 3 * len(GROUPS[g]) - 1:
57	        send(k, g, E[f"e{g}"], n, getattr(s, f"a2a_e{g}"))
58	    return n + 1
~~~

The x_v reads of line 92 stand ahead of the fourth xa_pe increment at line 93, so that gate holds for x_v; src/difft/ffn.py:56-57 sends at u of 3 * len(GROUPS[g]) - 1, ahead of oproj in the new list. The question now is whether renumbering e1 ahead of x0 in ROWS, to match sends and folds, cures the deadlock.

The run stops with I-4461 waiting for ex_v at 107 while ex_v is 100. src/common/own.py:15 makes PE wait for DVE * e - 3 = 10 * 11 - 3 = 107 in the fold of e1, number 11 in src/order.py:1. Events 0 to 9 give 100. The rest must come from x0, number 10, whose add waits for its own PE fold. The changed difft list in src/schedule.py calls (dex.fold_out, 1) ahead of (xex.attn_out,), so x0's PE fold stands behind the wait that needs it. The DVE wait for ex_pe at 23 with 20 present is the add of e1: 2 * 11 + 1. The list also sends e1 in down ahead of x0 in xblocks.oproj, while ROWS still has the old order.

~~~diff
--- a/src/order.py
+++ b/src/order.py
@@ -1,4 +1,4 @@
-ROWS = ("o0", "o1", "o2", "d0", "d1", "p0", "d2", "e0", "p1", "p2", "x0", "e1", "e2", "x1")
+ROWS = ("o0", "o1", "o2", "d0", "d1", "p0", "d2", "e0", "p1", "p2", "e1", "x0", "e2", "x1")
 E = {name: i for i, name in enumerate(ROWS)}
 Q = {name: i for i, name in enumerate(r for r in ROWS if r[0] != "e" and r != "x1")}
 
~~~

The fold of e1 will wait for ex_v 97 and its add will raise it from 100 to 110, so the fold of x0 at 107 follows. Both send buffers then alternate in send order. The kernel likely passes; a race in the moved loads is the remaining risk.

~~~text
tile_stack_gptneo_difft_gpt2xl.py: 40 modules, 1718 lines
Relative error of output 0 in the simulator: 4.188e-03
Relative error of output 1 in the simulator: 6.013e-03
Relative error of output 2 in the simulator: 7.322e-03
1 passed
~~~

## Why

The changed list in src/schedule.py calls (dex.fold_out, 1) ahead of (xex.attn_out,), while ROWS in src/order.py still numbered x0 10 and e1 11. So e1's fold made PE wait for ex_v at 107 (src/common/own.py:15). Events 0 to 9 give 100; the next counts belong to x0, whose add needs x0's PE fold, queued behind that wait. The run stopped with ex_v at 100 against 107. Exchanging x0 and e1 in ROWS, the only further edit, made the check pass. It also swapped their send buffers (src/common/exchange.py:3), so the pass alone does not isolate the fold counts; the stuck counts point to them. The folds of x0 and e1 were queued in ROWS order in the source before the change and in the version that passed, and against it in the version that deadlocked.

Read before the verdict: src/layout.py:1-60, src/difft/plan.py:1-56, src/gpt2xl/plan.py:1-72, src/schedule.py:42-121, src/common/own.py:1-62, src/difft/exchange.py:1-48, src/gpt2xl/exchange.py:1-48, src/schedule.py:1-41, src/gpt2xl/attn.py:5-84.
